# Will this change to a Trainium2 kernel pass its check?

The kernel runs 3 model parts in a row (unet, mamba780, pythia1b) on the 8 cores of one Trainium2 chip. It is written with Tile and Bass and kept as a source tree under src/, which a build step joins into one file. The check builds it, runs it in the instruction-level simulator with the race detector on, and compares the outputs with a reference. The source before the change passes.

## The change

~~~diff
--- a/src/common/exchange.py
+++ b/src/common/exchange.py
@@ -3,8 +3,8 @@
 LOCAL = 3
 SHORT = 2
 @contextmanager
-def opened(k, outs, pieces, stream=None):
-    with k.tc.collective(replica_groups=GROUP, shared_outs=outs, sems=pieces + (LOCAL if pieces > SHORT else 0), stream=stream) as cc:
+def opened(k, outs, pieces):
+    with k.tc.collective(replica_groups=GROUP, shared_outs=outs, sems=pieces + (LOCAL if pieces > SHORT else 0)) as cc:
         yield cc
 def exchange(k, cc, moves, form):
     left, incs, paced = k.nc.gpsimd.remote_dma_broadcast_local_sem_inc, [], len(moves) > SHORT
@@ -17,6 +17,10 @@
         cc.wait_inc(cc.sems[n % LOCAL - LOCAL], left, acquire_for_writing=[moves[n][1]], block_collective=True)
     for n, inc in enumerate(incs):
         cc.wait_inc(cc.sems[n], inc, acquire=[moves[n][0]])
+def piece(cc, n, move):
+    out, in_, pattern, sizes = move
+    inc = cc.remote_dma_broadcast_einops(out, in_, remote_sem=cc.sems[n], repeat=pattern, sizes=sizes)
+    cc.wait_inc(cc.sems[n], inc, acquire=[out])
 def gather(k, cc, moves):
     exchange(k, cc, moves, "repeat")
 def scatter(k, cc, moves):
--- a/src/mamba/project.py
+++ b/src/mamba/project.py
@@ -85,10 +85,11 @@
     a.activation(s.gate24[:], s.gate24[:], FN.Silu).then_inc(k.act, 1)
     silu(2)
     ahead(k, FN.Exp, 2).then_inc(k.act, 1)
-def project(k, loads):
+def project(k, loads, rows):
     s = k.s
     x = [getattr(s, f"xf{n}")[:] for n in range(5)]
-    with exchange.opened(k, [s.bcall[:]], 1) as cc:
+    with exchange.opened(k, [rows[0], s.bcall[:]], 2) as cc:
+        exchange.piece(cc, 0, rows)
         done = {(k.pe, 24): [*x, s.sel5[:], s.wu[:], s.wz[:], s.wdb[:], s.dtap[:], s.btap[:], s.ones[:], s.identf[:], s.u[:], s.ub[:], s.sq[:], s.rt[:], s.xg[:], *k.whole(*range(8))],
                 (k.act, 15): [s.bcl[:]], (k.act, 20): [*x, s.spare[:], s.act3[:], s.gate24[:], s.dtv[:], s.sq[:], s.rbc[:], s.dtc[:], s.mhalf[:], *k.whole(0, 2, 7)],
                 (k.dve, 26): [*x, s.xg[:], s.gamf[:], s.u[:], s.ub[:], s.rem[:], s.run[:], s.parts[:], s.hi[:], s.rt[:], s.rbc[:], s.gate24[:], s.ones96[:], s.dtc[:], *k.whole(0, 4, 5, 6, 7)],
@@ -98,5 +99,5 @@
             tensor_engine(k)
             vector_engine(k)
             scalar_engine(k)
-        exchange.gather(k, cc, [(s.bcall[:], s.bcl[:], "R p f -> S p R f", None)])
+        exchange.piece(cc, 1, (s.bcall[:], s.bcl[:], "R p f -> S p R f", None))
 
--- a/src/schedule.py
+++ b/src/schedule.py
@@ -30,8 +30,7 @@
     m_pr.taps(k)
     cache.turn_keys(k, 0, 12, (4, 5, 6, 7))
 def mamba(k):
-    proj.send_rows(k)
-    m_pr.project(k, p_loads.hidden(k))
+    m_pr.project(k, p_loads.hidden(k), proj.rows(k))
     m_in.local_moves(k)
     m_tail.tail(k, p_loads.head(k))
     m_out.send_tail(k)
--- a/src/unet/proj.py
+++ b/src/unet/proj.py
@@ -46,8 +46,6 @@
             a.wait_ge(k.pe, 5)
             a.copy(tok[:, :, 4, :], k.bank(5, 128, 128).rearrange("p (g m) -> p g m", g=4)).then_inc(k.act, 1)
         exchange.gather(k, cc, exchange.channels(xf, s.y0a, s.y0b, 384))
-def send_rows(k):
-    rows = k.y0d[:, 0:1280].rearrange("(a p) c -> p a c", p=128)
-    with exchange.opened(k, [rows], 1, stream="rows") as cc:
-        exchange.gather(k, cc, [(rows, k.s.y0tok[:], "R p a c -> S p a (R c)", None)])
+def rows(k):
+    return k.y0d[:, 0:1280].rearrange("(a p) c -> p a c", p=128), k.s.y0tok[:], "R p a c -> S p a (R c)", None
 
~~~

## Review

The diff moves the row exchange of y0d from its own collective with stream "rows" into the collective of project, on semaphore 0, with bcall on semaphore 1. What does src/common/exchange.py do in the source before the change, especially the waits that exchange issues and piece omits?

~~~text
$ cat -n src/common/exchange.py | sed -n '1,60p'
1	from contextlib import contextmanager
2	from src.common.types import GROUP
3	LOCAL = 3
4	SHORT = 2
5	@contextmanager
6	def opened(k, outs, pieces, stream=None):
7	    with k.tc.collective(replica_groups=GROUP, shared_outs=outs, sems=pieces + (LOCAL if pieces > SHORT else 0), stream=stream) as cc:
8	        yield cc
9	def exchange(k, cc, moves, form):
10	    left, incs, paced = k.nc.gpsimd.remote_dma_broadcast_local_sem_inc, [], len(moves) > SHORT
11	    for n, (out, in_, pattern, sizes) in enumerate(moves):
12	        mine = cc.sems[n % LOCAL - LOCAL] if paced else None
13	        if paced and n >= LOCAL:
14	            cc.wait_inc(mine, left, acquire_for_writing=[moves[n - LOCAL][1]], block_collective=True)
15	        incs.append(cc.remote_dma_broadcast_einops(out, in_, remote_sem=cc.sems[n], sizes=sizes, local_sem=mine, **{form: pattern}))
16	    for n in range(len(moves) - LOCAL, len(moves)) if paced else ():
17	        cc.wait_inc(cc.sems[n % LOCAL - LOCAL], left, acquire_for_writing=[moves[n][1]], block_collective=True)
18	    for n, inc in enumerate(incs):
19	        cc.wait_inc(cc.sems[n], inc, acquire=[moves[n][0]])
20	def gather(k, cc, moves):
21	    exchange(k, cc, moves, "repeat")
22	def scatter(k, cc, moves):
23	    exchange(k, cc, moves, "rearrange")
24	def channels(pieces, a, b, cols):
25	    rows = [a[32 * r : 32 * r + 32, 0:cols] for r in range(4)] + [b[:, 0:cols]]
26	    return [(pieces[r][:, :, 0:cols], rows[r], "R (p c) f -> S (R p) c f", dict(c=2, p=16)) for r in range(5)]
~~~

For two moves or fewer, lines 15 and 18-19 of exchange.py show exchange sending without a local semaphore and then waiting, which piece repeats; piece omits the paced waits. These lines did not show which engine or block runs the code of project, nor where its instructions stand relative to the collective. In src/mamba/project.py, what does the critical block of project list, and what else stands inside the collective?

~~~text
$ cat -n src/mamba/project.py | sed -n '80,105p'
80	    ahead(k, FN.Silu, 1)
81	    a.wait_ge(k.pe, 20)
82	    a.activation(s.bcl[:], k.bank(1, 32, T), FN.Silu).then_inc(k.act, 1)
83	    silu(0), silu(1)
84	    a.wait_ge(k.dve, 26)
85	    a.activation(s.gate24[:], s.gate24[:], FN.Silu).then_inc(k.act, 1)
86	    silu(2)
87	    ahead(k, FN.Exp, 2).then_inc(k.act, 1)
88	def project(k, loads):
89	    s = k.s
90	    x = [getattr(s, f"xf{n}")[:] for n in range(5)]
91	    with exchange.opened(k, [s.bcall[:]], 1) as cc:
92	        done = {(k.pe, 24): [*x, s.sel5[:], s.wu[:], s.wz[:], s.wdb[:], s.dtap[:], s.btap[:], s.ones[:], s.identf[:], s.u[:], s.ub[:], s.sq[:], s.rt[:], s.xg[:], *k.whole(*range(8))],
93	                (k.act, 15): [s.bcl[:]], (k.act, 20): [*x, s.spare[:], s.act3[:], s.gate24[:], s.dtv[:], s.sq[:], s.rbc[:], s.dtc[:], s.mhalf[:], *k.whole(0, 2, 7)],
94	                (k.dve, 26): [*x, s.xg[:], s.gamf[:], s.u[:], s.ub[:], s.rem[:], s.run[:], s.parts[:], s.hi[:], s.rt[:], s.rbc[:], s.gate24[:], s.ones96[:], s.dtc[:], *k.whole(0, 4, 5, 6, 7)],
95	                (k.pool, 1): [s.rt[:], s.mhalf[:]]}
96	        with k.tc.tile_critical(name="mamba_project", done=done):
97	            stream.issue(k, done, loads, [(k.dve, 10)], depth=4)
98	            tensor_engine(k)
99	            vector_engine(k)
100	            scalar_engine(k)
101	        exchange.gather(k, cc, [(s.bcall[:], s.bcl[:], "R p f -> S p R f", None)])
~~~

The diff names y0d, y0tok, bcall and bcl, and the other users of y0d, y0tok and bcall are not yet shown. Which lines of src allocate, write, read or release them?

~~~text
$ grep -rnE 'y0d|y0tok|bcall|bcl\b|send_rows|exchange\.opened|stream="' src
src/main.py:25:    k.y0d = nc.dram_tensor("y0_rows", [512, 1536], BF)
src/mamba/gates.py:17:    with k.tc.tile_critical(name="mamba_grams", done={(k.pe, 1): [s.bcall[:]], (k.act, 1): [s.gt[:], *k.whole(0)], (k.act, 2): [s.spare[:], s.mhalf[:]]}):
src/mamba/gates.py:20:                m = nc.tensor.matmul(k.bank(0, 128, n, at), lhsT=s.bcall[:, q, 128 * b : 128 * b + 128], rhs=s.bcall[:, 4 + q, T - n : T], start=q == 0, stop=q == 3)
src/mamba/intake.py:18:    nc.sync.dma_start(out=k.y0d[:, 1280:1536], in_=k.y0d[:, 0:256])
src/mamba/intake.py:20:    nc.sync.dma_start(out=s.xres24[:], in_=k.y0d[CUT:T, mine])
src/mamba/intake.py:21:    nc.sync.dma_start(out=s.xres[:], in_=k.y0d[0:T, mine].rearrange("(a p) c -> p a c", p=128))
src/mamba/output.py:8:    with exchange.opened(k, [s.mg24all[:], s.ss24all[:]], 2) as cc:
src/mamba/tail.py:11:    done = {(k.pe, 8): [*every, s.bcall[:], s.nsel[:], s.negmask[:], s.dtv[:], s.identf[:], *k.whole(0, 2, 4, 5, 6)], (k.act, 1): [s.ex24[:], *k.whole(4)],
src/mamba/tail.py:26:                m = t.matmul(k.bank(3, 128, TAIL, TAIL * b), lhsT=s.bcall[:, q, 128 * b : 128 * b + 128], rhs=s.bcall[:, 4 + q, CUT:T], start=q == 0, stop=q == 3)
src/mamba/project.py:82:    a.activation(s.bcl[:], k.bank(1, 32, T), FN.Silu).then_inc(k.act, 1)
src/mamba/project.py:91:    with exchange.opened(k, [s.bcall[:]], 1) as cc:
src/mamba/project.py:93:                (k.act, 15): [s.bcl[:]], (k.act, 20): [*x, s.spare[:], s.act3[:], s.gate24[:], s.dtv[:], s.sq[:], s.rbc[:], s.dtc[:], s.mhalf[:], *k.whole(0, 2, 7)],
src/mamba/project.py:101:        exchange.gather(k, cc, [(s.bcall[:], s.bcl[:], "R p f -> S p R f", None)])
src/mamba/plan.py:15:    ("bcall", "w_unet", 4096, (32, 8, 384), BF),
src/mamba/plan.py:26:    ("bcl", "act", 30848, (32, 384), BF),
src/mamba/ssd.py:68:    with exchange.opened(k, [d[:] for d in dst], 4) as cc:
src/last.py:5:    with exchange.opened(k, [*(m_out.rows(k, tt) for tt in range(3)), p_out.gathered(k)], 4) as cc:
src/pythia/intake.py:12:    with exchange.opened(k, [dst], 1) as cc:
src/pythia/output.py:8:    with exchange.opened(k, [s.parts8[:]], 1) as cc:
src/schedule.py:33:    proj.send_rows(k)
src/schedule.py:43:    k.nc.sync.dma_start(out=k.o[0][:, :], in_=k.y0d[:, 0:1280])
src/unet/proj.py:12:    with exchange.opened(k, [p[:] for p in xf], 5) as cc:
src/unet/proj.py:14:                (k.dve, 1): [s.y0a[:]], (k.dve, 2): [s.y0b[:], s.x1a[:], s.x1b[:], s.uvec[:], *k.whole(0, 2)], (k.act, 3): [s.y0tok[:], s.pb[:], *k.whole(2, 4, 5)]}
src/unet/proj.py:41:            tok = s.y0tok[:].rearrange("p g (m r) -> p g r m", r=5)
src/unet/proj.py:49:def send_rows(k):
src/unet/proj.py:50:    rows = k.y0d[:, 0:1280].rearrange("(a p) c -> p a c", p=128)
src/unet/proj.py:51:    with exchange.opened(k, [rows], 1, stream="rows") as cc:
src/unet/proj.py:52:        exchange.gather(k, cc, [(rows, k.s.y0tok[:], "R p a c -> S p a (R c)", None)])
src/unet/intake.py:21:    with exchange.opened(k, [p[:] for p in out], 5) as cc:
src/unet/plan.py:33:    ("y0tok", "w_unet", 13312, (128, 4, 160), BF),
src/unet/conv.py:42:    with exchange.opened(k, [p[:] for p in out], 5) as cc:
src/unet/attention.py:93:    with exchange.opened(k, [s.mixs_all[:], s.mixo_all[0:64], s.mixo_all[64:128]], 3) as cc:
~~~

Hazards now: bcall's memory in w_unet may be offered for writing earlier; the single stream may block or share semaphores. Where in docs are stream, shared_outs and the end of a collective described?

~~~text
$ grep -rnE 'collective\(|shared_outs|wait_inc|open send|stream=|local_sem' docs
(library or docs, not printed)
~~~

The grep in docs pointed to docs/trainium-docs/programming-models/02-tile.md lines 87, 120, 319, 328 and 329 for collectives. What do the lines around 319-329 say of wait_inc, streams, and semaphores in one collective?

~~~text
$ cat -n docs/trainium-docs/programming-models/02-tile.md | sed -n '300,345p'
(library or docs, not printed)
~~~

The docs page names concourse/tile.py for TileCollectiveContext. The plans show bcall at 4096 and y0tok at 13312 of w_unet. Where in lib/concourse/tile.py do the collective, its handshake and its waits stand?

~~~text
$ grep -rnE 'TileCollectiveContext|def (collective|wait_inc|remote_dma|__enter__|__exit__|_handshake|_open)|shared_outs|replica_group_handshake|block_collective' lib/concourse/tile.py
(library or docs, not printed)
~~~

The grep pointed to concourse/tile.py lines 603-806 for the collective and its wait_inc; its fields and wait_inc follow from 683. How does wait_inc order acquire tiles and tokens, and which engine carries the wait?

~~~text
$ cat -n lib/concourse/tile.py | sed -n '683,762p'
(library or docs, not printed)
~~~

What remains of wait_inc from line 763, and what does it make later sends of the same collective wait for?

~~~text
$ cat -n lib/concourse/tile.py | sed -n '763,842p'
(library or docs, not printed)
~~~

By lines 683-806, the marker of a wait_inc on one of the collective's own semaphores (not a kept one), without block_collective, executes nothing itself. The grep over tile.py was cut at 40 of 53 lines, so the opener of the collective is still unplaced. Where do its handshake, token and slots arise?

~~~text
$ grep -rnE '    def collective\b|    def collective\(|replica_group_handshake\(|_release_shared|release=|stream: |free_semaphores\(' lib/concourse/tile.py
(library or docs, not printed)
~~~

The grep pointed to tile.py line 2266 for the opener, with release of shared buffers at 2487 and 2500. What do lines from 2480 show of the release of shared_outs, now y0d and bcall together, and of the token that the sends carry?

~~~text
$ cat -n lib/concourse/tile.py | sed -n '2480,2550p'
(library or docs, not printed)
~~~

The release names both shared buffers at opening. The first grep over tile.py placed remote_dma_broadcast_einops at line 952. How does a send attach the entry barrier's wait, and does that still cover the second send, now traced after the critical section with an earlier send in front?

~~~text
$ cat -n lib/concourse/tile.py | sed -n '896,975p'
(library or docs, not printed)
~~~

By lines 972-974 of tile.py, the entry-barrier wait goes with the first operation of the collective in each basic block. src/mamba/intake.py lines 18-21 and src/schedule.py line 43 were listed as the readers of y0d. Which engine runs local_moves, and does project's own intake code use Pool?

~~~text
$ cat -n src/mamba/intake.py | sed -n '1,65p'
1	import concourse.bass as bass
2	from src.common.roots import inverse_root
3	from src.common.turn import turn
4	from src.common.types import FN, OP
5	from src.mamba.config import CHUNKS, CUT, D, EPS, ORDER, OUT, T, UH
6	def chunk(s, c):
7	    return getattr(s, f"xf{c % 5}")[:, c // 5, :]
8	def prepare(k):
9	    g, s = k.nc.gpsimd, k.s
10	    g.memset(s.sel5[:], 0.0)
11	    g.affine_select(out=s.sel5[:], in_=s.sel5[:], compare_op=OP.not_equal, fill=1.0, base=0, pattern=[[-1, 5], [1, 128]], channel_multiplier=-5)
12	    g.memset(s.u[:, :, UH - 3 : UH], 0.0)
13	    g.memset(s.ub[:, UH - 3 : UH], 0.0)
14	    g.memset(s.ones96[:], 1.0)
15	    g.memset(s.parts[96:128], 0.0)
16	def local_moves(k):
17	    nc, s = k.nc, k.s
18	    nc.sync.dma_start(out=k.y0d[:, 1280:1536], in_=k.y0d[:, 0:256])
19	    mine = bass.ds(k.pid * OUT, OUT)
20	    nc.sync.dma_start(out=s.xres24[:], in_=k.y0d[CUT:T, mine])
21	    nc.sync.dma_start(out=s.xres[:], in_=k.y0d[0:T, mine].rearrange("(a p) c -> p a c", p=128))
22	def repeat(k):
23	    for n in range(2):
24	        for a in range(5):
25	            m = k.nc.tensor.matmul(k.bank(n, 128, T), lhsT=k.s.sel5[:, a, :], rhs=chunk(k.s, 2 * a + n)[0:26], start=a == 0, stop=a == 4)
26	        m.then_inc(k.pe, 1)
27	def gains(k):
28	    for i, c in enumerate(ORDER):
29	        if c >= 10:
30	            k.nc.vector.wait_ge(k.pe, i)
31	        k.nc.vector.tensor_scalar(k.s.xg[:, c, :], chunk(k.s, c) if c < 10 else k.bank(c - 10, 128, T), k.s.gamf[:, c : c + 1], None, OP.mult).then_inc(k.dve, 1)
32	def squares(k):
33	    for i, c in enumerate(ORDER):
34	        if i >= 4:
35	            k.nc.scalar.wait_ge(k.pe, i - 3)
36	        if c >= 10:
37	            k.nc.scalar.wait_ge(k.dve, i + 1)
38	        k.nc.scalar.activation(k.s.sq[:, i % 4, :], chunk(k.s, c) if c < 10 else k.bank(c - 10, 128, T), FN.Square).then_inc(k.act, 1)
39	def summed(k, i):
40	    k.nc.tensor.wait_ge(k.act, i + 1)
41	    for tt in range(3):
42	        m = k.nc.tensor.matmul(k.bank(7, 128, 1, tt), lhsT=k.s.sq[:, i % 4, 128 * tt : 128 * tt + 128], rhs=k.s.ones[:, 0:1], start=i == 0 and tt == 0, stop=i == CHUNKS - 1,
43	                               skip_group_check=True)
44	    m.then_inc(k.pe, 1)
45	def root(k, pe, dve):
46	    k.nc.vector.wait_ge(k.pe, pe)
47	    k.nc.vector.tensor_scalar(k.s.rt[:, 0:3], k.bank(7, 128, 3), 1.0 / D, EPS, OP.mult, OP.add).then_inc(k.dve, 1)
48	    k.nc.gpsimd.wait_ge(k.dve, dve + 1)
49	    inverse_root(k, k.s.rt[:, 4:7], k.s.rt[:, 0:3]).then_inc(k.pool, 1)
50	def spread(k):
51	    k.nc.tensor.wait_ge(k.pool, 1)
52	    for tt in range(3):
53	        m = turn(k, k.bank(3, 128, 128, 128 * tt), k.s.rt[:, 4 + tt : 5 + tt].broadcast_to([128, 128]))
54	    m.then_inc(k.pe, 1)
~~~

Pool's part of the section waits for a k.dve count and signals k.pool (intake.py lines 48-49); local_moves reads y0d on sync. By its width, y0tok ends at 13312 + 4*160*2 = 14592; bcall ends at 4096 + 8*384*2 = 10240. Unread: the base allocator of slots and the other sections. Does the changed kernel pass?

## Verdict

1. The change sends y0d inside project's collective on sems[0], with bcall on sems[1]; the stream "rows" and its separate entry barrier go.
2. Early write into bcall: both old and new code open its collective before section mamba_project, and the ready signal releases each shared buffer. bcall takes 4096 to 10240 of w_unet, y0tok 13312 to 14592, so they do not overlap. Closed.
3. y0d: src shows no access before the rows exchange. Its readers, intake.py 18-21 and schedule.py 43, follow; piece keeps acquire=[out]. Closed.
4. Entry barrier: the first operation of the collective in each basic block carries the wait, and the token keeps both sends in order on Pool. Closed.
5. Counts: the pieces use separate slots. Closed as far as read; the base allocator was not.
6. Blocking, the weightiest risk: the rows now wait for the xf arrivals through the shared token, but those arrivals need no rows. The unblocked wait executes nothing on Pool, so Pool reaches its part of the section and then the bcall send. No cycle appears.

Forecast: passes.

## The check

~~~text
tile_stack_unet_mamba780_pythia1b.py: 41 modules, 1602 lines
Relative error of output 0 in the simulator: 3.061e-03
Relative error of output 1 in the simulator: 4.608e-03
Relative error of output 2 in the simulator: 5.429e-03
1 passed
~~~

## What the pass rests on

The change passes; the numerical errors are small, which does not show why. piece's acquire=[out] on sems[0] is what the readers of y0d in intake.py 18-21 appear to rest on. Where does lib/concourse/bass.py define remote_wait_inc, and does it assert anything on acquire?

~~~text
$ grep -rnE 'def remote_wait_inc|acquire=|acquire:|acquire_for_writing:' lib/concourse/bass.py
(library or docs, not printed)
~~~

The grep pointed to concourse/bass.py line 848 and showed no assertion. Lines 811-880 hold the send and the wait. What do they demand of acquire?

~~~text
$ cat -n lib/concourse/bass.py | sed -n '808,880p'
(library or docs, not printed)
~~~

The rest of the send in concourse/tile.py, from line 975, is unread. Does the send order this core's later reads of out_ap behind anything but wait_inc?

~~~text
$ cat -n lib/concourse/tile.py | sed -n '975,1022p'
(library or docs, not printed)
~~~

Where in lib/concourse/tile.py or its stub is the acquire list of a remote wait turned into dependencies, and is an unnamed buffer refused?

~~~text
$ grep -rnE 'acquire_for_writing|must name|names no buffer|data_deps_only|InstRemoteWaitInc' lib/concourse/tile_rust.pyi
(nothing)
~~~

The grep on the stub printed nothing, and the lines 975-1009 of tile.py show no ordering of this core's readers behind the arrivals. Safety appears to rest most on acquire=[out] for the rows. Does the check fail when the marker on sems[0] names the source y0tok instead of y0d, while bcall stays acquired?

The acquire=[out] of piece makes later reads of y0d wait until the row sends of the peers have arrived on sems[0]. The DMAs of local_moves on the sync queue (src/mamba/intake.py 18-21) read y0d and carry no wait of their own. If the marker for piece 0 names y0tok instead, nothing that was read orders these DMAs behind the remote writes, since bcall is counted on sems[1] and the DMAs do not read it. The race detector should name the tensor y0_rows in a RaceCondition.

~~~diff
--- a/src/common/exchange.py
+++ b/src/common/exchange.py
@@ -20,7 +20,7 @@
 def piece(cc, n, move):
     out, in_, pattern, sizes = move
     inc = cc.remote_dma_broadcast_einops(out, in_, remote_sem=cc.sems[n], repeat=pattern, sizes=sizes)
-    cc.wait_inc(cc.sems[n], inc, acquire=[out])
+    cc.wait_inc(cc.sems[n], inc, acquire=[out if n else in_])
 def gather(k, cc, moves):
     exchange(k, cc, moves, "repeat")
 def scatter(k, cc, moves):
~~~

The build should succeed and the simulator should stop with a data race (RaceCondition) on y0_rows, between a remote row write from a peer and a sync DMA of local_moves that reads y0d.

~~~text
tile_stack_unet_mamba780_pythia1b.py: 41 modules, 1602 lines
E   concourse.bass_interp.WorkerFailure: Worker process crashed during simulation: 4 (exit code 1), 6 (exit code 1), 8 (exit code 1)
E   Worker 4 raised bass_rust.NonfiniteError: y0_rows has 131072 nan elements, 100%
E   caused by RuntimeError: in instruction I-2006: OpDebugInfo(OpDebugInfoData { op_name: None, tensorizer_id: None, filename: Some("tile_stack_unet_mamba780_pythia1b.py"), lineno: Some(428), bass_funcname: Some("mamba_intake__local_moves"), kernel_name: Some("test_tile_stack_unet_mamba780_pythia1b:timed_kernel"), 
E   (The other workers' errors are in this exception's `raised`, and on stderr.)
1 failed
~~~

## Why

In the changed kernel, piece in src/common/exchange.py announces the row arrivals on sems[0] with acquire=[out], here y0d, so the later sync DMAs of local_moves in src/mamba/intake.py wait for the peers' rows. The try changed only that acquire, to the source y0tok, and the check failed: worker 4 stopped in local_moves with all 131072 elements nan, 512 times 256, the size of the slice that line 18 reads. The runs do not isolate the separate semaphore for bcall or the shared entry barrier.

The verdict was right; the try's forecast slipped in expecting a RaceCondition, where the printed error is a NonfiniteError on y0_rows.

The rows exchange passed with its wait acquiring the destination y0d, before and after the merge, and failed when that wait acquired the source y0tok instead.

Read before the verdict: src/common/exchange.py:1-60, src/mamba/project.py:80-105, docs/trainium-docs/programming-models/02-tile.md:300-345, lib/concourse/tile.py:683-762, lib/concourse/tile.py:763-842, lib/concourse/tile.py:2480-2550, lib/concourse/tile.py:896-975, src/mamba/intake.py:1-65.
